# Will this change to a Trainium2 kernel pass its check?

The kernel runs 3 model parts in a row (nomic, lumina, bloom560) on the 8 cores of one Trainium2 chip. It is written with Tile and Bass and kept as a source tree under src/, which a build step joins into one file. The check builds it, runs it in the instruction-level simulator with the race detector on, and compares the outputs with a reference. The source before the change passes.

## The change

~~~diff
--- a/src/common/consts.py
+++ b/src/common/consts.py
@@ -24,7 +24,7 @@
     def __init__(self, nc, arena):
         table = nc.inline_tensor(_tables(), name="const_mats")
         mats = arena.tile("c_f32", [P, 4, P], F32)
-        nc.sync.dma_start(out=mats[:], in_=table[:, :, :])
+        nc.gpsimd.dma_start(out=mats[:], in_=table[:, :, :])
         low = self.low = arena.tile("c_bf", [P, 4, P], BF)
         nc.vector.tensor_copy(low[:], mats[:])
         self.ident_f = mats[:, 0, :]
--- a/src/lumina/attend.py
+++ b/src/lumina/attend.py
@@ -1,33 +1,14 @@
-from src.common import exchange, project
+from src.common import exchange
 from src.common.attention import Attention, Block, halves
 from src.common.kinds import ALU, BF, P
-from src.lumina.config import BLOCK, COLS, HALF_CHUNKS, HEADS, QUERY_BLOCKS, SCALE, TILES, TOKENS
-from src.lumina.fold import V
+from src.lumina.config import BLOCK, HEADS, QUERY_BLOCKS, SCALE, TOKENS
 def _store(send, top, q0, w):
     good, _ = halves(top)
     out = send[good, q0 // BLOCK : (q0 + w) // BLOCK, :]
     cut = lambda x: x.rearrange("p (s n) -> p s n", n=BLOCK)
     return lambda vector, mix, inv: vector.tensor_tensor(out, cut(mix), cut(inv), ALU.mult)
-def _values(x, wf, ones, bv, v, t0):
-    def fill(att, i):
-        nc, pipe, ps = att.nc, att.pipe, att.mix[i % 2]
-        pipe.wait("tensor", att.free.get(("mix", i % 2)))
-        view = ps[:, : 2 * COLS].rearrange("p (t e) -> p t e", e=COLS)
-        for t in range(2):
-            pairs = [(x[:, t0 + t, c, :], wf[:, c, V]) for c in range(HALF_CHUNKS)]
-            last = project.accumulate(nc, view[:, t, :], pairs + [(ones, bv)])
-        pipe.wait("scalar", pipe.mark("tensor", last))
-        v4 = v[:, t0 : t0 + 2].rearrange("p t h n -> p t (h n)")
-        nc.scalar.copy(v[:, t0 : t0 + 2, 0:3:2, 0:64], view.rearrange("p t (h e) -> p t h e", e=64)[:, :, 0:3:2, :])
-        done = pipe.mark("scalar", nc.scalar.copy(v4[:, :, 192:256], view[:, :, 64:128]))
-        att.free["mix", i % 2] = done
-        return done
-    return fill
-def attend(nc, tc, arena, pipe, consts, q, k, x, wf, bv):
+def attend(nc, tc, arena, pipe, consts, q, k, v):
     send = [arena.tile(f"l_send{h}", [P if h == 1 else 64, 8, BLOCK], BF) for h in range(HEADS)]
-    v = arena.tile("l_v", [P, TILES, HEADS, 128], BF)
-    for h in range(HEADS):
-        nc.vector.memset(v[:, :, h, 0:64] if h == 1 else v[:, :, h, 64:128], 1.0)
     att = Attention(arena, pipe, consts, "l", TOKENS, TOKENS, SCALE)
     blocks = [
         Block(q[h], k[h], lambda t, h=h: v[:, t, h, :], q0, w, h != 1, _store(send[h], h != 1, q0, w), send[h])
@@ -35,10 +16,9 @@
     ]
     pipe.begin()
     with tc.tile_critical(name="l_att", done=pipe.done):
-        att.run(blocks, [_values(x, wf, consts.ones_b[0:1, :], bv[0:1, :], v, t0) for t0 in range(0, TILES, 2)])
-        pipe.close(att.tiles() + [(v, ("tensor", "scalar")), (x, ("tensor",)), (wf, ("tensor",)), (bv, ("tensor",)),
-                                  (consts.ones_b, ("tensor",)), *[(t, ("tensor", "vector")) for t in q],
-                                  *[(t, ("tensor",)) for t in k]], att.stored.values())
+        att.run(blocks, [])
+        pipe.close(att.tiles() + [(v, ("tensor",)), *[(t, ("tensor", "vector")) for t in q], *[(t, ("tensor",)) for t in k]],
+                   att.stored.values())
     recv = [arena.tile(f"l_recv{i}", [P if i == 0 else 64, 8, BLOCK], BF) for i in range(2)]
     parts = [(recv[1][:], send[2][:]), (recv[0][0:64], send[0][:]), (recv[0][64:128], send[1][64:128])]
     exchange.all_to_all(tc, parts, "R p S n -> S p R n")
--- a/src/lumina/plan.py
+++ b/src/lumina/plan.py
@@ -20,13 +20,13 @@
     Buf("l_mod0b", CHUNKS * 2, "n.ffn", "n.rest"),
     Buf("l_mod0w", CHUNKS * 256, "n.ffn", "n.rest"),
     *[Buf(f"l_w{h}", HALF_CHUNKS * 3 * COLS * 2, "n.mix", "n.rest") for h in range(2)],
-    Buf("l_wf", HALF_CHUNKS * 3 * COLS * 2, "n.ffn", "l.att"),
+    Buf("l_wf", HALF_CHUNKS * 3 * COLS * 2, "n.ffn", "l.qkv"),
     Buf("l_fold", 2 * 3 * COLS * 4, "n.ffn", "n.ffn"),
     Buf("l_bqk", 3 * 4, "n.ffn", "l.qkv"),
-    Buf("l_bv", COLS * 2, "n.ffn", "l.att"),
+    Buf("l_bv", COLS * 2, "n.ffn", "l.qkv"),
     Buf("l_hat", HALF_CHUNKS * BLOCK * 2, "l.in", "l.in"),
     Buf("l_xn", HALF_CHUNKS * BLOCK * 2, "l.in", "l.qkv"),
-    Buf("l_xall", 8 * HALF_CHUNKS * BLOCK * 2, "l.in", "l.att"),
+    Buf("l_xall", 8 * HALF_CHUNKS * BLOCK * 2, "l.in", "l.qkv"),
     *[Buf(f"l_{k}{i}", 512 * 2, "l.qkv", "l.qkv") for k in ("sq", "ta", "tb", "nrm") for i in range(2)],
     *[Buf(f"l_rms{i}", 512 * 4, "l.qkv", "l.qkv") for i in range(2)],
     *[Buf(f"l_{k}_{g}", TOKENS * 2, "n.ffn", "l.qkv") for k in ("cos", "sin") for g in ("q", "k", "qk")],
@@ -34,7 +34,7 @@
     Buf("l_swapped", 4 * 4, "n.ffn", "n.ffn"),
     Buf("l_eps", 4, "n.in", "l.qkv"),
     *[Buf(f"l_{k}{h}", TOKENS * 2, "l.qkv", "l.att") for k in "qk" for h in range(HEADS)],
-    Buf("l_v", TILES * HEADS * 256, "l.att", "l.att"),
+    Buf("l_v", TILES * HEADS * 256, "l.qkv", "l.att"),
     *attention.bufs(Buf, "l", TOKENS, TOKENS, "l.att", "l.att"),
     *[Buf(f"l_send{i}", 8 * BLOCK * 2, "l.att", "l.mix") for i in range(3)],
     *[Buf(f"l_recv{i}", 8 * BLOCK * 2, "l.att", "l.mix") for i in range(2)],
--- a/src/lumina/qkv.py
+++ b/src/lumina/qkv.py
@@ -1,9 +1,16 @@
+from src.common import project
 from src.common.kinds import ACT, ALU, BF, EXP_SET, F32, P
-from src.lumina.config import BLOCK, EPS, HALF_CHUNKS, HEADS, TOKENS
+from src.lumina.config import BLOCK, COLS, EPS, HALF_CHUNKS, HEADS, TOKENS
+from src.lumina.fold import V
 TILES = ((1, "k"), (0, "q"), (2, "qk"))
 class Heads:
-    def __init__(self, nc, arena, pipe, consts, x, wf, bias, tables):
-        self.nc, self.pipe, self.consts, self.x, self.wf, self.bias, self.tables = nc, pipe, consts, x, wf, bias, tables
+    def __init__(self, nc, arena, pipe, consts, x, fold, tables):
+        self.nc, self.pipe, self.consts, self.x, self.tables = nc, pipe, consts, x, tables
+        self.wf, self.bias, self.bv = fold.out, fold.bias, fold.bv
+        self.v = arena.tile("l_v", [P, TOKENS // P, HEADS, 128], BF)
+        for h in range(HEADS):
+            nc.vector.memset(self.v[:, :, h, 0:64] if h == 1 else self.v[:, :, h, 64:128], 1.0)
+        self.pv = arena.bank("qk3", [P, 2, COLS])
         self.q, self.k = ([arena.tile(f"l_{key}{h}", [P, TOKENS], BF) for h in range(HEADS)] for key in "qk")
         for tile in self.q + self.k:
             nc.gpsimd.memset(tile[64:128, :], 0.0)
@@ -14,7 +21,7 @@
         pair = lambda key, dtype: [arena.tile(f"l_{key}{i}", [P, 512], dtype) for i in range(2)]
         self.sq, self.nrm, self.a, self.b = (pair(key, BF) for key in ("sq", "nrm", "ta", "tb"))
         self.rms = pair("rms", F32)
-        self.ps = [arena.bank(f"qk{i}", [P, 512]) for i in range(4)]
+        self.ps = [arena.bank(f"qk{i}", [P, 512]) for i in range(3)]
         self.ms, self.turn = ([arena.bank(f"{key}{i}", [P, 512]) for i in range(2)] for key in ("ms", "turn"))
         self.homes = {"k": self.k[0:2], "q": self.q[0:2], "qk": (self.q[2], self.k[2])}
         self.units = [(at, gain, b) for at, gain in TILES for b in range(2)]
@@ -23,14 +30,24 @@
         return self.marks.get((what, u))
     def project(self, u):
         at, _, b = self.units[u]
-        self.pipe.wait("tensor", self.at("normed", u - 4))
-        out = self.ps[u % 4][:].rearrange("p (r n) -> p r n", n=BLOCK)
+        self.pipe.wait("tensor", self.at("normed", u - 3))
+        out = self.ps[u % 3][:].rearrange("p (r n) -> p r n", n=BLOCK)
         for c in range(HALF_CHUNKS):
             last = self.nc.tensor.matmul(out, self.wf[:, c, 128 * at : 128 * at + 128], self.x[:, 4 * b : 4 * b + 4, c, :],
                                          start=c == 0, stop=c == HALF_CHUNKS - 1)
         self.pipe.wait("scalar", self.pipe.mark("tensor", last), self.at("ms", u - 2))
-        one = self.nc.scalar.activation(self.sq[u % 2][:], self.ps[u % 4][:], ACT.Square, bias=self.bias[:, at : at + 1])
+        one = self.nc.scalar.activation(self.sq[u % 2][:], self.ps[u % 3][:], ACT.Square, bias=self.bias[:, at : at + 1])
         self.marks["sq", u] = self.pipe.mark("scalar", one)
+    def values(self, t0):
+        nc, pipe, v = self.nc, self.pipe, self.v
+        pipe.wait("tensor", self.at("v", t0 - 2))
+        for t in range(2):
+            pairs = [(self.x[:, t0 + t, c, :], self.wf[:, c, V]) for c in range(HALF_CHUNKS)]
+            last = project.accumulate(nc, self.pv[:, t, :], pairs + [(self.consts.ones_b[0:1, :], self.bv[0:1, :])])
+        pipe.wait("scalar", pipe.mark("tensor", last))
+        parts = self.pv[:].rearrange("p t (h e) -> p t h e", e=64)
+        nc.scalar.copy(v[:, t0 : t0 + 2, 0:3:2, 0:64], parts[:, :, 0:3:2, :])
+        self.marks["v", t0] = pipe.mark("scalar", nc.scalar.copy(v[:, t0 : t0 + 2, 1, 64:128], parts[:, :, 1, :]))
     def norm(self, u):
         nc, pipe, i = self.nc, self.pipe, u % 2
         pipe.wait("tensor", self.marks["sq", u], self.at("ln", u - 2))
@@ -41,7 +58,7 @@
         pipe.wait("vector", pipe.mark("scalar", nc.scalar.activation(self.rms[i][:], self.rms[i][:], ACT.Exp, scale=-0.5)))
         pipe.wait("vector", self.at("cos", u - 2), self.at("turned", u - 2))
         at = self.units[u][0]
-        one = nc.vector.scalar_tensor_tensor(self.nrm[i][:], self.ps[u % 4][:], self.bias[:, at : at + 1], self.rms[i][:], ALU.add, ALU.mult)
+        one = nc.vector.scalar_tensor_tensor(self.nrm[i][:], self.ps[u % 3][:], self.bias[:, at : at + 1], self.rms[i][:], ALU.add, ALU.mult)
         self.marks["normed", u] = pipe.mark("vector", one)
     def rotate(self, u):
         nc, pipe, i = self.nc, self.pipe, u % 2
@@ -71,13 +88,16 @@
                     self.rotate(s - 2)
                 if 0 <= s - 1 < n:
                     self.norm(s - 1)
+                if 2 <= s < 2 + TOKENS // P // 2:
+                    self.values(2 * (s - 2))
             tables = [t for pair in self.tables.values() for t in pair]
             self.pipe.close(
                 [(t, ("vector",)) for t in self.q + self.k + tables + self.a + self.b]
                 + [(t, ("tensor", "scalar", "vector")) for t in self.ps] + [(t, ("tensor", "scalar")) for t in self.ms] + [(t, ("tensor", "vector")) for t in self.turn]
                 + [(t, ("scalar", "vector")) for t in self.rms] + [(t, ("tensor", "scalar")) for t in self.sq]
                 + [(t, ("tensor", "vector")) for t in self.nrm]
+                + [(self.v, ("scalar",)), (self.pv, ("tensor", "scalar")), (self.bv, ("tensor",)), (self.consts.ones_b, ("tensor",))]
                 + [(self.x, ("tensor",)), (self.wf, ("tensor",)), (self.consts.low, ("tensor",)), (self.bias, ("scalar", "vector")), (self.eps, ("scalar",))]
             )
-        return self.q, self.k
+        return self.q, self.k, self.v
 
--- a/src/nomic/mix.py
+++ b/src/nomic/mix.py
@@ -6,12 +6,13 @@
         for r in range(8):
             last = nc.tensor.matmul(ps[:, n0 : n0 + n], mix[:, r, :], wo[:, r, n0 : n0 + n], start=r == 0, stop=r == 7)
     return last
-def normed(nc, arena, tag, ps, x):
-    n = x.shape[0]
-    z = arena.tile(tag + "_z", [n, DIM], F32)
+def statistics(nc, arena, tag, ps, x):
+    z = arena.tile(tag + "_z", [x.shape[0], DIM], F32)
     nc.vector.tensor_tensor(z[:], ps, x, ALU.add)
-    hat = arena.tile(tag + "_hat", [n, DIM], BF)
-    norm.row_norm(nc, arena, tag + "_ln", z[:], DIM, EPS, hat[:])
+    return z, *norm.row_stats(nc, arena, tag + "_ln", z[:], DIM, EPS)
+def normed(nc, arena, tag, z, mean, rstd):
+    hat = arena.tile(tag + "_hat", [z.shape[0], DIM], BF)
+    nc.vector.tensor_scalar(hat[:], z[:], mean, rstd, ALU.subtract, ALU.mult)
     return hat
 def turned(nc, arena, consts, tag, hat, cols):
     x1t = arena.tile(tag + "_x1t", [P, CHUNKS, hat.shape[0]], BF)
--- a/src/nomic/rest.py
+++ b/src/nomic/rest.py
@@ -5,9 +5,10 @@
 class Rest:
     def __init__(self, nc, arena, consts, blocks):
         self.nc, self.arena, self.consts, self.blocks = nc, arena, consts, blocks
-    def normed(self, ps, x):
-        self.hat = mix_mod.normed(self.nc, self.arena, "nr", ps, x)
+    def statistics(self, ps, x):
+        self.stats = mix_mod.statistics(self.nc, self.arena, "nr", ps, x)
     def turned(self, cols, rows):
+        self.hat = mix_mod.normed(self.nc, self.arena, "nr", *self.stats)
         self.x1t = mix_mod.turned(self.nc, self.arena, self.consts, "nr", self.hat, cols)
         self.x1 = mix_mod.scaled(self.nc, self.arena, "nr", self.hat, rows)
     def gate_up(self):
--- a/src/schedule.py
+++ b/src/schedule.py
@@ -43,11 +43,12 @@
         tc.manual_schedule(engines={ENG.PE, ENG.Activation, ENG.DVE}),
     ):
         arena = Arena(tc, sbuf, psum, BUFS, BANKS, STAGES)
-        _layers(nc, tc, arena, stream_mod.Stream(tc, arena), consts_mod.Consts(nc, arena), Pipe(tc, "att"), ins, outs)
-def _layers(nc, tc, arena, stream, consts, pipe, ins, outs):
+        stream = stream_mod.Stream(tc, arena)
+        tiles = n_inputs.load_x(nc, arena, stream, ins)
+        _layers(nc, tc, arena, stream, consts_mod.Consts(nc, arena), Pipe(tc, "att"), ins, outs, tiles)
+def _layers(nc, tc, arena, stream, consts, pipe, ins, outs, tiles):
     scope = nc.named_scope
     with scope("n_in"):
-        tiles = n_inputs.load_x(nc, arena, stream, ins)
         raw = n_inputs.load_heads(arena, stream, ins)
         tables = n_inputs.load_tables(arena, stream, ins)
         own_mod = l_mod.OwnPart(nc, arena, stream, ins)
@@ -77,10 +78,11 @@
         blocks = pages.load()
         rest = Rest(nc, arena, consts, blocks)
         project.keep_warm(nc, arena, consts, "turned", 12)
-        hat = n_mix.normed(nc, arena, "n", ps[:, : n_config.DIM], own[:])
+        stats = n_mix.statistics(nc, arena, "n", ps[:, : n_config.DIM], own[:])
+        rest.statistics(ps_rest[:, : n_config.DIM], own_rest[:])
+        nc.scalar.preload_act_table_set(SILU_SET)
+        hat = n_mix.normed(nc, arena, "n", *stats)
         x1t = n_mix.turned(nc, arena, consts, "n", hat, n_cols)
-        rest.normed(ps_rest[:, : n_config.DIM], own_rest[:])
-        nc.scalar.preload_act_table_set(SILU_SET)
     with scope("n_ffn"):
         hooks = {3: lambda: rest.turned(n_cols, n_rows), **ahead.hooks()}
         x1 = n_mix.scaled(nc, arena, "n", hat, n_rows)
@@ -101,7 +103,7 @@
         y_rest = rest.finish(n_rows)
         gate_a = l_mod.gate(nc, arena, own_mod.every, "a", l_config.GATE_A)
     with scope("l_qkv"):
-        q, k = l_qkv.Heads(nc, arena, pipe, consts, x, fold.out, fold.bias, ahead.tables.out).run(tc)
+        q, k, v = l_qkv.Heads(nc, arena, pipe, consts, x, fold, ahead.tables.out).run(tc)
     wo = l_weights.out_pages(stream, ins)
     pages = stream_mod.Pages(l_weights.mlp_pages(stream, ins))
     pages.load(1)
@@ -112,7 +114,7 @@
             part.keep()
             part.send(x[:])
     with scope("l_att"):
-        recv = l_attend.attend(nc, tc, arena, pipe, consts, q, k, x, fold.out, fold.bv)
+        recv = l_attend.attend(nc, tc, arena, pipe, consts, q, k, v)
     with scope("b_keys"):
         cache.turn(nc, consts)
     with scope("l_mix"):
~~~

## Review

The diff moves the V projection from attend.py into Heads in src/lumina/qkv.py and asks the arena for a bank "qk3" of shape [P, 2, COLS], while the ring self.ps shrinks from four to three. This look follows from that hunk: in the unchanged file, which waits, marks and closing lists surround project, norm and rotate, and in which order do the steps of run issue them?

~~~text
$ cat -n src/lumina/qkv.py | sed -n '1,80p'
1	from src.common.kinds import ACT, ALU, BF, EXP_SET, F32, P
2	from src.lumina.config import BLOCK, EPS, HALF_CHUNKS, HEADS, TOKENS
3	TILES = ((1, "k"), (0, "q"), (2, "qk"))
4	class Heads:
5	    def __init__(self, nc, arena, pipe, consts, x, wf, bias, tables):
6	        self.nc, self.pipe, self.consts, self.x, self.wf, self.bias, self.tables = nc, pipe, consts, x, wf, bias, tables
7	        self.q, self.k = ([arena.tile(f"l_{key}{h}", [P, TOKENS], BF) for h in range(HEADS)] for key in "qk")
8	        for tile in self.q + self.k:
9	            nc.gpsimd.memset(tile[64:128, :], 0.0)
10	        for tile in self.k:
11	            nc.gpsimd.memset(tile[64:65, :], 1.0)
12	        self.eps = arena.tile("l_eps", [P, 1], F32)
13	        nc.gpsimd.memset(self.eps[:], EPS)
14	        pair = lambda key, dtype: [arena.tile(f"l_{key}{i}", [P, 512], dtype) for i in range(2)]
15	        self.sq, self.nrm, self.a, self.b = (pair(key, BF) for key in ("sq", "nrm", "ta", "tb"))
16	        self.rms = pair("rms", F32)
17	        self.ps = [arena.bank(f"qk{i}", [P, 512]) for i in range(4)]
18	        self.ms, self.turn = ([arena.bank(f"{key}{i}", [P, 512]) for i in range(2)] for key in ("ms", "turn"))
19	        self.homes = {"k": self.k[0:2], "q": self.q[0:2], "qk": (self.q[2], self.k[2])}
20	        self.units = [(at, gain, b) for at, gain in TILES for b in range(2)]
21	        self.marks = {}
22	    def at(self, what, u):
23	        return self.marks.get((what, u))
24	    def project(self, u):
25	        at, _, b = self.units[u]
26	        self.pipe.wait("tensor", self.at("normed", u - 4))
27	        out = self.ps[u % 4][:].rearrange("p (r n) -> p r n", n=BLOCK)
28	        for c in range(HALF_CHUNKS):
29	            last = self.nc.tensor.matmul(out, self.wf[:, c, 128 * at : 128 * at + 128], self.x[:, 4 * b : 4 * b + 4, c, :],
30	                                         start=c == 0, stop=c == HALF_CHUNKS - 1)
31	        self.pipe.wait("scalar", self.pipe.mark("tensor", last), self.at("ms", u - 2))
32	        one = self.nc.scalar.activation(self.sq[u % 2][:], self.ps[u % 4][:], ACT.Square, bias=self.bias[:, at : at + 1])
33	        self.marks["sq", u] = self.pipe.mark("scalar", one)
34	    def norm(self, u):
35	        nc, pipe, i = self.nc, self.pipe, u % 2
36	        pipe.wait("tensor", self.marks["sq", u], self.at("ln", u - 2))
37	        self.marks["ms", u] = pipe.mark("tensor", nc.tensor.matmul(self.ms[i][:], self.consts.head_mean, self.sq[i][:], start=True, stop=True))
38	        pipe.wait("scalar", self.marks["ms", u], self.at("normed", u - 2))
39	        self.marks["ln", u] = pipe.mark("scalar", nc.scalar.activation(self.rms[i][:], self.ms[i][:], ACT.Ln, bias=self.eps[:]))
40	        pipe.wait("scalar", self.marks["ln", u])
41	        pipe.wait("vector", pipe.mark("scalar", nc.scalar.activation(self.rms[i][:], self.rms[i][:], ACT.Exp, scale=-0.5)))
42	        pipe.wait("vector", self.at("cos", u - 2), self.at("turned", u - 2))
43	        at = self.units[u][0]
44	        one = nc.vector.scalar_tensor_tensor(self.nrm[i][:], self.ps[u % 4][:], self.bias[:, at : at + 1], self.rms[i][:], ALU.add, ALU.mult)
45	        self.marks["normed", u] = pipe.mark("vector", one)
46	    def rotate(self, u):
47	        nc, pipe, i = self.nc, self.pipe, u % 2
48	        _, gain, b = self.units[u]
49	        span = slice(512 * b, 512 * b + 512)
50	        cos, sin = self.tables[gain]
51	        pipe.wait("tensor", self.marks["normed", u], self.at("sin", u - 2))
52	        self.marks["turned", u] = pipe.mark("tensor", nc.tensor.matmul(self.turn[i][:], self.consts.turn_pair, self.nrm[i][:], start=True, stop=True))
53	        pipe.wait("vector", self.marks["normed", u])
54	        self.marks["cos", u] = pipe.mark("vector", nc.vector.tensor_tensor(self.a[i][:], self.nrm[i][:], cos[:, span], ALU.mult))
55	        pipe.wait("vector", self.marks["turned", u])
56	        self.marks["sin", u] = pipe.mark("vector", nc.vector.tensor_tensor(self.b[i][:], self.turn[i][:], sin[:, span], ALU.mult))
57	        pipe.wait("vector", self.marks["sin", u])
58	        for h, home in enumerate(self.homes[gain]):
59	            rows = slice(64 * h, 64 * h + 64)
60	            last = nc.vector.tensor_tensor(home[0:64, span], self.a[i][rows], self.b[i][rows], ALU.add)
61	        pipe.mark("vector", last)
62	    def run(self, tc):
63	        n = len(self.units)
64	        self.pipe.begin()
65	        with tc.tile_critical(name="l_qkv", done=self.pipe.done):
66	            self.nc.scalar.preload_act_table_set(EXP_SET)
67	            for s in range(n + 2):
68	                if s < n:
69	                    self.project(s)
70	                if 0 <= s - 2 < n:
71	                    self.rotate(s - 2)
72	                if 0 <= s - 1 < n:
73	                    self.norm(s - 1)
74	            tables = [t for pair in self.tables.values() for t in pair]
75	            self.pipe.close(
76	                [(t, ("vector",)) for t in self.q + self.k + tables + self.a + self.b]
77	                + [(t, ("tensor", "scalar", "vector")) for t in self.ps] + [(t, ("tensor", "scalar")) for t in self.ms] + [(t, ("tensor", "vector")) for t in self.turn]
78	                + [(t, ("scalar", "vector")) for t in self.rms] + [(t, ("tensor", "scalar")) for t in self.sq]
79	                + [(t, ("tensor", "vector")) for t in self.nrm]
80	                + [(self.x, ("tensor",)), (self.wf, ("tensor",)), (self.consts.low, ("tensor",)), (self.bias, ("scalar", "vector")), (self.eps, ("scalar",))]
~~~

Lines 25 to 45 show that slot u of the ring is rewritten after the mark "normed", and lines 67 to 73 show norm trailing project by one step, so with three slots "normed" of u - 3 is marked before project(u). The diff asks arena.bank and arena.tile for placements by name. Which lines of src/ define Arena, Pipe, bank and the bank table, and which names of banks lie in it?

~~~text
$ grep -rnE 'class Arena|class Pipe|def (bank|tile|wait|mark|close|begin|done)\b|BANKS|class (Bank|Buf)|"qk|"mix|Bank\(|const_mats|class (Stream|Pages)' src
src/main.py:5:        **{f"nomic_w_{k}": (None, FOUR) for k in "qkv"},
src/bloom560/inputs.py:43:        stream.load(self.wqkv, [(self.wqkv[:, i], _wide(ins, "w_" + key)) for i, key in enumerate("qkv")])
src/schedule.py:2:from src.banks import BANKS, STAGES
src/schedule.py:45:        arena = Arena(tc, sbuf, psum, BUFS, BANKS, STAGES)
src/banks.py:4:BANKS = {
src/banks.py:5:    "xt": Banks(0, 1, 2), "qk": Banks(2, 1, 2), "turn": Banks(4, 1, 2), "vec": Banks(6, 1, 1), "mod": Banks(7, 1, 1),
src/banks.py:6:    **{f"{key}{i}": Banks(at, 1, 1) for key, places in (("ms", (0, 1)), ("qk", (2, 3, 6, 7)), ("turn", (4, 5)))
src/banks.py:9:    "mix0": Banks(6, 1, 1), "mix1": Banks(7, 1, 1),
src/banks.py:12:    "mix_out0": Banks(0, 1, 1), "mix_out1": Banks(1, 1, 1), "mix_out2": Banks(2, 1, 1),
src/common/norm.py:16:    def close(self, eps):
src/common/arena.py:3:class Buf(NamedTuple):
src/common/arena.py:8:class Banks(NamedTuple):
src/common/arena.py:37:class Arena:
src/common/arena.py:43:    def tile(self, name, shape, dtype, bufs=1):
src/common/arena.py:45:    def bank(self, name, shape, dtype=F32):
src/common/pipe.py:2:class Pipe:
src/common/pipe.py:7:    def begin(self):
src/common/pipe.py:11:    def mark(self, engine, inst):
src/common/pipe.py:15:    def wait(self, engine, *marks):
src/common/pipe.py:20:    def close(self, tiles, early=()):
src/common/stream.py:5:class Stream:
src/common/stream.py:32:class Pages:
src/common/consts.py:25:        table = nc.inline_tensor(_tables(), name="const_mats")
src/common/attention.py:21:        self.mix = [arena.bank(f"mix{i}", [P, 512]) for i in range(2)]
src/common/attention.py:103:            pipe.wait("tensor", made, *((self.free.get(("mix", i % 2)), self.values) if t == 0 else ()))
src/common/attention.py:121:            self.free["mix", i % 2] = self.free["inv", i % 2] = last
src/nomic/inputs.py:15:    parts = [(raw[:, i], ins[f"nomic_w_{k}"].rearrange("(p c) n -> p c n", p=P)) for i, k in enumerate("qkv")]
src/nomic/attend.py:27:        pipe.wait("tensor", att.free.get(("mix", i % 2)))
src/nomic/attend.py:35:        att.free["mix", i % 2] = done
src/nomic/qkv.py:21:        ps = self.arena.bank("qk", [P, w])
src/lumina/mix.py:14:        ps = arena.bank(f"mix_out{g}", [P, 512])
src/lumina/tables.py:4:GAINS = ("q", "k", "qk")
src/lumina/plan.py:32:    *[Buf(f"l_{k}_{g}", TOKENS * 2, "n.ffn", "l.qkv") for k in ("cos", "sin") for g in ("q", "k", "qk")],
src/lumina/plan.py:36:    *[Buf(f"l_{k}{h}", TOKENS * 2, "l.qkv", "l.att") for k in "qk" for h in range(HEADS)],
src/lumina/fold.py:11:    def begin(self, scale, shift, shift_wide):
src/lumina/weights.py:10:            for i, k in enumerate("qkv")
src/lumina/attend.py:14:        pipe.wait("tensor", att.free.get(("mix", i % 2)))
src/lumina/attend.py:23:        att.free["mix", i % 2] = done
src/lumina/qkv.py:3:TILES = ((1, "k"), (0, "q"), (2, "qk"))
src/lumina/qkv.py:7:        self.q, self.k = ([arena.tile(f"l_{key}{h}", [P, TOKENS], BF) for h in range(HEADS)] for key in "qk")
(43 lines in all)
~~~

The hits place "qk" rings at banks 2, 3, 6 and 7 in src/banks.py line 6, so "qk3" is bank 7, and "mix0" and "mix1" at 6 and 7. Line 103 of src/common/attention.py makes the tensor engine wait on self.values, while the diff now passes an empty list of fillers to att.run. What does run do with an empty list, where is self.values set, and which reads of v remain ordered?

~~~text
$ cat -n src/common/attention.py | sed -n '62,141p'
62	        for t in range(n):
63	            last = nc.tensor.matmul(ps[64:65, t * P : (t + 1) * P], low[:, t : t + 1], self.consts.ident, start=True, stop=True)
64	        turned = self.free["low", i % 2] = pipe.mark("tensor", last)
65	        engine = "vector" if self.single else "scalar"
66	        copy = nc.vector.tensor_copy if self.single else nc.scalar.copy
67	        pipe.wait(engine, turned)
68	        self.ready = self.free["st", slot] = pipe.mark(engine, copy(b.q[64:65, b.q0 : b.q0 + b.w], ps[64:65, : b.w]))
69	    def next_st(self):
70	        slot = self.n_st % 2
71	        self.n_st += 1
72	        self.pipe.wait("tensor", self.free.get(("st", slot)))
73	        return slot, self.st[slot]
74	    def block(self, i, blocks, units, after):
75	        nc, pipe, tiles, b = self.nc, self.pipe, self.nk // P, blocks[i]
76	        mix, prob, slots = self.mix[i % 2], self.prob[i % 2], []
77	        mine, later = units.get(i + 1, []), units.get(i + 2, [])
78	        def scores(t):
79	            slot, ps = self.next_st()
80	            pipe.wait("tensor", self.ready)
81	            one = nc.tensor.matmul(ps[:, : b.w], b.k[:, t * P : (t + 1) * P], b.q[:, b.q0 : b.q0 + b.w], start=True, stop=True)
82	            slots.append((slot, pipe.mark("tensor", one)))
83	        def take(these, n):
84	            for _ in range(min(n, len(these))):
85	                these.pop(0)()
86	        def due(t):
87	            n, steps = len(mine) + sum(taken), tiles - 2
88	            return min(n, -(-(t + 1) * n // steps)) - sum(taken)
89	        taken = []
90	        scores(0)
91	        scores(1)
92	        for t in range(tiles):
93	            slot, done = slots[t]
94	            pipe.wait("scalar", done, self.free.get(("prob", i % 2)) if t == 0 else None)
95	            made = pipe.mark("scalar", nc.scalar.activation(prob[:, t, : b.w], self.st[slot][:, : b.w], ACT.Exp, scale=self.scale))
96	            self.free["st", slot] = made
97	            if t == 2 and after:
98	                after()
99	            if t == tiles - 1 and i + 1 < len(blocks):
100	                self.rows(i + 1, blocks[i + 1])
101	            if t + 2 < tiles:
102	                scores(t + 2)
103	            pipe.wait("tensor", made, *((self.free.get(("mix", i % 2)), self.values) if t == 0 else ()))
104	            last = nc.tensor.matmul(mix[:, : b.w], b.v(t), prob[:, t, : b.w], start=t == 0, stop=t == tiles - 1)
105	            n = due(t)
106	            take(mine, n)
107	            taken.append(n)
108	        self.free["prob", i % 2] = pipe.mark("tensor", last)
109	        take(later, LEAD)
110	        return self.inverse(i, b)
111	    def inverse(self, i, b):
112	        nc, pipe = self.nc, self.pipe
113	        good, sums = halves(b.top)
114	        mix, inv = self.mix[i % 2], self.inv[i % 2]
115	        pipe.wait("scalar", self.free["prob", i % 2], self.free.get(("inv", i % 2)))
116	        pipe.wait("scalar", pipe.mark("scalar", nc.scalar.activation(inv[good, : b.w], mix[sums, : b.w], ACT.Ln)))
117	        made = pipe.mark("scalar", nc.scalar.activation(inv[good, : b.w], inv[good, : b.w], ACT.Exp, scale=-1.0))
118	        def store():
119	            pipe.wait("vector", made)
120	            last = pipe.mark("vector", b.store(nc.vector, mix[good, : b.w], inv[good, : b.w]))
121	            self.free["mix", i % 2] = self.free["inv", i % 2] = last
122	            self.stored[id(b.home)] = (b.home, last)
123	        return store
124	    def run(self, blocks, fillers):
125	        self.nc.scalar.preload_act_table_set(EXP_SET)
126	        self.values, after = None, None
127	        units = {i: self.score_units(i, b) for i, b in enumerate(blocks)}
128	        first = units.pop(0)
129	        for n in range(max(len(first), len(fillers))):
130	            if n < len(fillers):
131	                self.values = fillers[n](self, n)
132	            if n < len(first):
133	                first[n]()
134	        self.rows(0, blocks[0])
135	        for _ in range(min(LEAD, len(units[1]))):
136	            units[1].pop(0)()
137	        for i in range(len(blocks)):
138	            after = self.block(i, blocks, units, after)
139	        after()
140	def bufs(make, tag, nk, chunk, first, last):
141	    out = [make(f"{tag}_prob{i}", nk // P * 1024, first, last) for i in range(2)]
~~~

With an empty list the loop of lines 129 to 133 issues the score units alone and self.values stays None, so line 103 waits on made and the mix mark only; reads of v then rest on whatever the arena and Tile order across the two critical sections. This follows from class Arena at src/common/arena.py line 37: how are names placed in SBUF and PSUM, and what hands a slot from one tile to the next?

~~~text
$ cat -n src/common/arena.py | sed -n '1,60p'
1	from typing import NamedTuple
2	from src.common.kinds import BANK, F32
3	class Buf(NamedTuple):
4	    name: str
5	    nbytes: int
6	    first: str
7	    last: str
8	class Banks(NamedTuple):
9	    first: int
10	    size: int
11	    slots: int
12	ORDERS = (
13	    lambda size, life: (-size,),
14	    lambda size, life: (-size * life,),
15	    lambda size, life: (-life, -size),
16	    lambda size, life: (-(size > 4096), -life, -size),
17	)
18	def layout(bufs, stages, limit):
19	    when = {s: i for i, s in enumerate(stages)}
20	    spans = [(b.name, -(-b.nbytes // 64) * 64, when[b.first], when[b.last]) for b in bufs]
21	    assert len({s[0] for s in spans}) == len(spans) and all(lo <= hi for _, _, lo, hi in spans)
22	    best, least = None, limit + 1
23	    for order in ORDERS:
24	        placed, top = [], 0
25	        for name, size, lo, hi in sorted(spans, key=lambda s: (order(s[1], s[3] - s[2] + 1), s)):
26	            spot = 0
27	            for start, end in sorted((s, s + n) for _, s, n, l, h in placed if l <= hi and h >= lo):
28	                if start - spot >= size:
29	                    break
30	                spot = max(spot, end)
31	            placed.append((name, spot, size, lo, hi))
32	            top = max(top, spot + size)
33	        if top < least:
34	            best, least = {name: spot for name, spot, *_ in placed}, top
35	    assert best is not None, f"the plan does not fit in {limit} bytes"
36	    return best
37	class Arena:
38	    def __init__(self, tc, sbuf, psum, bufs, banks, stages):
39	        self.tc, self.nc, self._sbuf, self._psum = tc, tc.nc, sbuf, psum
40	        self.at = layout(bufs, stages, tc.nc.sbuf_bytes_remaining - 1024)
41	        self.size = {b.name: b.nbytes for b in bufs}
42	        self.banks = banks
43	    def tile(self, name, shape, dtype, bufs=1):
44	        return self._sbuf.tile(list(shape), dtype, name=name, tag=name, bufs=bufs, offset=self.at[name])
45	    def bank(self, name, shape, dtype=F32):
46	        first, size, slots = self.banks[name]
47	        full = [*shape]
48	        return self._psum.tile(full, dtype, name=name, tag=f"{name}_{size}", bufs=slots, offset=first * BANK,
49	                               padded_shape=None)
~~~

The same lines of src/common/attention.py call pipe.wait and pipe.mark, and the diff shows a pipe.close in each of the two sections, and the grep put class Pipe at src/common/pipe.py line 2. This look follows from the changed lists handed to pipe.close: does wait skip None, which semaphores count the marks, and what do the pairs of tile and engines in close lead to?

~~~text
$ cat -n src/common/pipe.py | sed -n '1,50p'
1	ENGINES = ("tensor", "vector", "scalar", "gpsimd")
2	class Pipe:
3	    def __init__(self, tc, name):
4	        self.nc = tc.nc
5	        self.sems = {e: tc.alloc_semaphore(f"{name}_{e}") for e in ENGINES}
6	        self.begin()
7	    def begin(self):
8	        self.count = dict.fromkeys(ENGINES, 0)
9	        self.seen = {e: dict.fromkeys(ENGINES, 0) for e in ENGINES}
10	        self.done = {}
11	    def mark(self, engine, inst):
12	        inst.then_inc(self.sems[engine], 1)
13	        self.count[engine] += 1
14	        return engine, self.count[engine]
15	    def wait(self, engine, *marks):
16	        for mark in marks:
17	            if mark is not None and self.seen[engine][mark[0]] < mark[1]:
18	                getattr(self.nc, engine).wait_ge(self.sems[mark[0]], mark[1])
19	                self.seen[engine][mark[0]] = mark[1]
20	    def close(self, tiles, early=()):
21	        for engine in ENGINES:
22	            mine = [tile[:] for tile, engines in tiles if engine in engines]
23	            if self.count[engine]:
24	                self.done[(self.sems[engine], self.count[engine])] = mine
25	        for tile, (engine, count) in early:
26	            self.done.setdefault((self.sems[engine], count), []).append(tile[:])
~~~

The arena takes a tile's offset from a layout of sizes and stage spans and a bank's offset from the bank table, and the pipe skips None and counts marks on one semaphore for each engine; the arena itself orders no slot, which leaves that to Tile. The diff's last hunk of src/schedule.py shows part.send(x[:]) just before attend, while the plan now ends l_xall at "l.qkv". What stands between Heads.run and attend?

~~~text
$ cat -n src/schedule.py | sed -n '44,123p'
44	    ):
45	        arena = Arena(tc, sbuf, psum, BUFS, BANKS, STAGES)
46	        _layers(nc, tc, arena, stream_mod.Stream(tc, arena), consts_mod.Consts(nc, arena), Pipe(tc, "att"), ins, outs)
47	def _layers(nc, tc, arena, stream, consts, pipe, ins, outs):
48	    scope = nc.named_scope
49	    with scope("n_in"):
50	        tiles = n_inputs.load_x(nc, arena, stream, ins)
51	        raw = n_inputs.load_heads(arena, stream, ins)
52	        tables = n_inputs.load_tables(arena, stream, ins)
53	        own_mod = l_mod.OwnPart(nc, arena, stream, ins)
54	        own_mod.load()
55	        wo = n_weights.out_page(stream, ins)
56	        pages = stream_mod.Pages(n_weights.mlp_pages(stream, ins))
57	        pages.load(8)
58	    with scope("n_qkv"):
59	        heads = n_qkv.Heads(nc, arena, consts)
60	        heads.run(tiles, raw, tables)
61	    with scope("n_in"):
62	        own, own_rest = n_inputs.load_own(nc, arena, consts, ins)
63	        n_rows = n_inputs.load_rows(nc, arena, ins)
64	        n_cols, l_vecs = n_inputs.load_columns(nc, arena, ins), l_mod.load_vectors(nc, arena, ins)
65	    with scope("n_att"):
66	        recv = n_attend.attend(nc, tc, arena, pipe, consts, heads.q, heads.k, heads.xt, heads.sel)
67	    with scope("l_ahead"):
68	        n_cols, l_vecs = n_cols.turn(consts), l_vecs.turn(consts)
69	        own_mod.multiply(l_vecs, (0, 1))
70	    with scope("n_mix"):
71	        ps, ps_rest = arena.bank("acc6", [P, 1024]), arena.bank("r_acc", [n_config.REST, 1024])
72	        n_mix.project_mix(nc, ps, recv[:, :, 0 : n_config.MAIN], wo)
73	        n_mix.project_mix(nc, ps_rest, recv[:, :, n_config.MAIN :], wo)
74	        own_mod.load()
75	        fold = l_fold.Fold(nc, arena, l_weights.load_qkv(stream, ins))
76	        ahead = l_ahead.Ahead(nc, tc, arena, consts, own_mod, fold, l_tables.load(arena, stream, ins), l_vecs)
77	        blocks = pages.load()
78	        rest = Rest(nc, arena, consts, blocks)
79	        project.keep_warm(nc, arena, consts, "turned", 12)
80	        hat = n_mix.normed(nc, arena, "n", ps[:, : n_config.DIM], own[:])
81	        x1t = n_mix.turned(nc, arena, consts, "n", hat, n_cols)
82	        rest.normed(ps_rest[:, : n_config.DIM], own_rest[:])
83	        nc.scalar.preload_act_table_set(SILU_SET)
84	    with scope("n_ffn"):
85	        hooks = {3: lambda: rest.turned(n_cols, n_rows), **ahead.hooks()}
86	        x1 = n_mix.scaled(nc, arena, "n", hat, n_rows)
87	        acc = arena.bank("acc6", [P, 1024])
88	        glu.run(nc, arena, "n", "n_glu", x1t[:].unsqueeze(1), blocks, len(blocks), [(acc, slice(0, n_config.MAIN), 1)], n_config.DIM, hooks=hooks)
89	    with scope("n_rest"):
90	        rest.gate_up()
91	    with scope("n_ln2"):
92	        y = arena.tile("n_y", [P, n_config.DIM], BF)
93	        n_mix.last_norm(nc, arena, "n", acc[:, : n_config.DIM], x1, n_rows, y[:])
94	    with scope("l_in"):
95	        x = l_normed.normed_input(nc, tc, arena, consts, y)
96	        stream.hold(x[:])
97	    with scope("n_rest"):
98	        rest.activate()
99	        ahead.fold.biases()
100	        rest.down()
101	        y_rest = rest.finish(n_rows)
102	        gate_a = l_mod.gate(nc, arena, own_mod.every, "a", l_config.GATE_A)
103	    with scope("l_qkv"):
104	        q, k = l_qkv.Heads(nc, arena, pipe, consts, x, fold.out, fold.bias, ahead.tables.out).run(tc)
105	    wo = l_weights.out_pages(stream, ins)
106	    pages = stream_mod.Pages(l_weights.mlp_pages(stream, ins))
107	    pages.load(1)
108	    cache = b_cache.Keys(arena, stream, ins["bloom560_k_past"])
109	    with scope("n_out"):
110	        n_out = [Gather(tc, f"n_out_{i}", t) for i, t in enumerate((y, y_rest))]
111	        for part in n_out:
112	            part.keep()
113	            part.send(x[:])
114	    with scope("l_att"):
115	        recv = l_attend.attend(nc, tc, arena, pipe, consts, q, k, x, fold.out, fold.bv)
116	    with scope("b_keys"):
117	        cache.turn(nc, consts)
118	    with scope("l_mix"):
119	        x2, both = l_mix.run(nc, arena, consts, recv, wo, gate_a, y, ahead.scale_m, ahead.mod)
120	        l_mlp.swap_tokens(tc, both)
121	        stream.hold(both[:, 1])
122	        pages.load(2)
123	    with scope("b_ahead"):
~~~

Between Heads.run and attend lines 105 to 113 of src/schedule.py issue out_pages, pages.load(1), cache Keys and the two Gather sends with x; the functions behind them are still unseen. The diff also keeps rest's z and statistics until hook 3 of n_ffn. This look follows from both: which banks and stages share places, and which spans have the nr_ and n_ tiles?

~~~text
$ grep -rnE 'Banks\(|Bank\(|STAGES =|"n\.(in|mix|ffn)", ?"|Buf\(f?"(nr|\{t|n_(z|ln|hat|y|x1))|\{tag\}|row_stats|"nr"' src
src/schedule.py:36:PAGES = [Buf("page", stream_mod.PAGES * stream_mod.PAGE, "n.in", "b.ffn")]
src/banks.py:2:STAGES = ["n.in", "n.qkv", "n.att", "n.mix", "n.ffn", "n.ln2", "l.in", "n.rest", "l.qkv", "l.att", "l.mix", "l.ffn",
src/banks.py:5:    "xt": Banks(0, 1, 2), "qk": Banks(2, 1, 2), "turn": Banks(4, 1, 2), "vec": Banks(6, 1, 1), "mod": Banks(7, 1, 1),
src/banks.py:6:    **{f"{key}{i}": Banks(at, 1, 1) for key, places in (("ms", (0, 1)), ("qk", (2, 3, 6, 7)), ("turn", (4, 5)))
src/banks.py:8:    "score0": Banks(0, 2, 1), "score1": Banks(2, 2, 1), "st0": Banks(4, 1, 1), "st1": Banks(5, 1, 1),
src/banks.py:9:    "mix0": Banks(6, 1, 1), "mix1": Banks(7, 1, 1),
src/banks.py:10:    "acc6": Banks(0, 2, 1), "r_acc": Banks(2, 2, 1), "turned": Banks(6, 1, 1), "l_turned": Banks(6, 1, 2), "n_glu": Banks(4, 1, 2),
src/banks.py:11:    "r_glu0": Banks(2, 1, 1), "r_glu1": Banks(3, 1, 1), "r_glu2": Banks(4, 1, 1),
src/banks.py:12:    "mix_out0": Banks(0, 1, 1), "mix_out1": Banks(1, 1, 1), "mix_out2": Banks(2, 1, 1),
src/banks.py:13:    "acc": Banks(0, 3, 1), "acc_other": Banks(3, 3, 1), "glu": Banks(6, 1, 2), "glu2": Banks(3, 1, 1), "glu3": Banks(4, 1, 1),
src/banks.py:14:    "kt": Banks(3, 1, 2), "b_vec": Banks(0, 1, 1), "bq": Banks(0, 1, 1), "bv": Banks(1, 1, 1), "bs": Banks(2, 1, 1), "bn": Banks(3, 1, 1),
src/banks.py:15:    "bt": Banks(4, 1, 1), "bm": Banks(5, 1, 1), "stat": Banks(6, 1, 2),
src/common/norm.py:22:def row_stats(nc, arena, tag, x, d, eps):
src/common/norm.py:27:    mean, rstd = row_stats(nc, arena, tag, x, d, eps)
src/common/arena.py:8:class Banks(NamedTuple):
src/common/consts.py:17:    Buf("c_f32", 4 * P * 4, "n.in", "b.ffn"),
src/common/consts.py:18:    Buf("c_bf", 4 * P * 2, "n.in", "b.ffn"),
src/common/consts.py:19:    Buf("c_mask", 8, "n.in", "b.ffn"),
src/common/consts.py:20:    Buf("c_ones_f", P * 4, "n.in", "b.ffn"),
src/common/consts.py:21:    Buf("c_ones_b", P * 2, "n.in", "b.ffn"),
src/common/rope.py:5:        nat = arena.tile(f"{tag}_{key}_nat", [P, tokens // P, 32], BF)
src/common/rope.py:12:        self.wide = [arena.tile(f"{tag}_{key}_wide", [P, self.near, P], BF) for key in ("cos", "sin")]
src/common/rope.py:13:        self.tables = [arena.tile(f"{tag}_{key}", [P, self.near * P], BF) for key in ("cos", "sin")]
src/common/attention.py:22:        self.prob = [arena.tile(f"{tag}_prob{i}", [P, nk // P, 512], BF) for i in range(2)]
src/common/attention.py:23:        self.inv = [arena.tile(f"{tag}_inv{i}", [P, 512], F32) for i in range(2)]
src/common/attention.py:141:    out = [make(f"{tag}_prob{i}", nk // P * 1024, first, last) for i in range(2)]
src/common/attention.py:142:    out += [make(f"{tag}_inv{i}", 2048, first, last) for i in range(2)]
src/nomic/mix.py:30:    mean, rstd = norm.row_stats(nc, arena, tag + "_ln", z[:], DIM, EPS)
src/nomic/plan.py:6:    *[Buf(f"n_x{t}", 2 * DIM * 2, "n.in", "n.qkv") for t in range(0, TILES, 2)],
src/nomic/plan.py:7:    Buf("n_xt", CHUNKS * TOKENS * 2, "n.in", "n.att"),
src/nomic/plan.py:14:    *[Buf(f"n_{k}_nat", TILES * 32 * 2, "n.in", "n.qkv") for k in ("cos", "sin")],
src/nomic/plan.py:15:    *[Buf(f"n_{k}_wide", TILES * 256, "n.in", "n.qkv") for k in ("cos", "sin")],
src/nomic/plan.py:16:    *[Buf(f"n_{k}", TOKENS * 2, "n.in", "n.qkv") for k in ("cos", "sin")],
src/nomic/plan.py:17:    Buf("n_wqkv", 3 * CHUNKS * 192 * 2, "n.in", "n.qkv"),
src/nomic/plan.py:18:    Buf("n_wsel", 3 * CHUNKS * 128 * 2, "n.in", "n.att"),
src/nomic/plan.py:29:    Buf("n_z", DIM * 4, "n.mix", "n.mix"),
src/nomic/plan.py:30:    Buf("n_z2", DIM * 4, "n.ln2", "n.ln2"),
src/nomic/plan.py:31:    Buf("n_hat", DIM * 2, "n.mix", "n.ln2"),
src/nomic/plan.py:32:    Buf("n_x1t", CHUNKS * 256, "n.mix", "n.ffn"),
src/nomic/plan.py:33:    Buf("n_x1", DIM * 4, "n.mix", "n.ln2"),
(78 lines in all)
~~~

The grep shows "n_z" ending at "n.mix", "r_acc" at banks 2 and 3, "mod" at 7 and st0, st1 at 4 and 5, but its forty lines stop before the nr_ spans of src/nomic/plan.py. The diff makes rest.turned, run as hook 3 of n_ffn, read nr's z, mean and rstd and allocate its hat. Until which stage do these tiles own their bytes?

~~~text
$ cat -n src/nomic/plan.py | sed -n '19,70p'
19	    *[Buf(f"n_{k}", n * 512 * 2, "n.qkv", "n.qkv") for k, n in (("raw", 4), ("ta", 2), ("tb", 2))],
20	    Buf("n_qall", TOKENS * 2, "n.qkv", "n.qkv"),
21	    Buf("n_q0", TOKENS * 2, "n.qkv", "n.att"),
22	    Buf("n_q1", TOKENS, "n.qkv", "n.att"),
23	    Buf("n_k0", TOKENS * 2, "n.qkv", "n.att"),
24	    Buf("n_k1", TOKENS * 2, "n.qkv", "n.att"),
25	    Buf("n_v", TILES * 2 * 128 * 2, "n.att", "n.att"),
26	    *attention.bufs(Buf, "n", TOKENS, KEY_CHUNK, "n.att", "n.att"),
27	    *[Buf(f"n_send{i}", 8 * BLOCK * 2, "n.att", "n.mix") for i in range(2)],
28	    Buf("n_recv", 8 * BLOCK * 2, "n.att", "n.mix"),
29	    Buf("n_z", DIM * 4, "n.mix", "n.mix"),
30	    Buf("n_z2", DIM * 4, "n.ln2", "n.ln2"),
31	    Buf("n_hat", DIM * 2, "n.mix", "n.ln2"),
32	    Buf("n_x1t", CHUNKS * 256, "n.mix", "n.ffn"),
33	    Buf("n_x1", DIM * 4, "n.mix", "n.ln2"),
34	    Buf("n_y", DIM * 2, "n.ln2", "l.mix"),
35	    *glu.bufs(Buf, "n", MAIN, 1, "n.ffn", "n.ffn"),
36	    *row_bufs(Buf, "n_ln", "n.mix", "n.ln2"),
37	    Buf("nr_z", DIM * 4, "n.mix", "n.ffn"),
38	    Buf("nr_z2", DIM * 4, "n.rest", "n.rest"),
39	    Buf("nr_hat", DIM * 2, "n.mix", "n.ffn"),
40	    Buf("nr_x1t", CHUNKS * REST * 2, "n.mix", "n.rest"),
41	    Buf("nr_x1", DIM * 4, "n.mix", "n.rest"),
42	    Buf("nr_act", 2 * 8 * REST * 2, "n.rest", "n.rest"),
43	    Buf("nr_hid", HID_TILES * REST * 2, "n.rest", "n.rest"),
44	    Buf("nr_down", CHUNKS * REST * 2, "n.rest", "n.rest"),
45	    Buf("nr_y", DIM * 2, "n.rest", "l.att"),
46	    *row_bufs(Buf, "nr_ln", "n.mix", "n.rest"),
47	]
~~~

Lines 37, 39 and 46 of src/nomic/plan.py keep nr_z and nr_hat to n.ffn and the nr_ln rows to n.rest, so hook 3 reads bytes that the layout still reserves. Line 113 of src/schedule.py hands x to Gather.send after the last stage that l_xall now has. This look follows from class Gather, imported there, and stream.hold(x[:]): where are these defined, and which lines touch their argument?

~~~text
$ grep -rnE 'class Gather|def (send|keep|hold|load|all_to_all|_ready|begin)|hold\(|\.send\(|gate|after|critical|from_|gpsimd\.|sync\.|priority|Semaphore|semaphore' src/common
src/common/pipe.py:5:        self.sems = {e: tc.alloc_semaphore(f"{name}_{e}") for e in ENGINES}
src/common/pipe.py:7:    def begin(self):
src/common/stream.py:8:        self.sems = [tc.alloc_semaphore(f"load{i}") for i in range(DEPTH)]
src/common/stream.py:10:    def load(self, tile, parts, queue="sync"):
src/common/stream.py:14:        with self.tc.tile_critical(done={(sem, 16 * len(parts)): [tile[:], *(ap.tensor.ap() for ap in self.behind)]}):
src/common/stream.py:21:    def hold(self, *aps):
src/common/stream.py:35:    def load(self, n=None):
src/common/project.py:11:def keep_warm(nc, arena, consts, bank, n):
src/common/consts.py:27:        nc.sync.dma_start(out=mats[:], in_=table[:, :, :])
src/common/consts.py:34:        rank = nc.sync.partition_id()
src/common/consts.py:35:        nc.sync.dma_start(out=self.mask[:], in_=masks[bass.ds(rank, 1), :].squeeze(0).partition_broadcast(P))
src/common/consts.py:36:        self.pid = nc.gpsimd.partition_id()
src/common/rope.py:2:def load_tables(arena, stream, tag, cos, sin, tokens, queue="sync"):
src/common/vectors.py:15:                    nc.gpsimd.dma_start(out=home, in_=part.rearrange("(a e) -> a e", a=1))
src/common/vectors.py:17:                nc.gpsimd.dma_start(out=self.rows[start : start + rows, :], in_=vec.rearrange("(c p) -> c p", p=P))
src/common/vectors.py:28:    nc.gpsimd.dma_start(out=out[:], in_=vec.rearrange("(a n) -> a n", a=1).squeeze(0).partition_broadcast(P))
src/common/attention.py:50:            best = self.nc.vector.reduce_max(out, ps[:, : self.chunk], AX.X, negate=True)
src/common/attention.py:74:    def block(self, i, blocks, units, after):
src/common/attention.py:97:            if t == 2 and after:
src/common/attention.py:98:                after()
src/common/attention.py:126:        self.values, after = None, None
src/common/attention.py:138:            after = self.block(i, blocks, units, after)
src/common/attention.py:139:        after()
src/common/exchange.py:8:def all_to_all(tc, pairs, pattern):
src/common/glu.py:6:def products(nc, ps, x, gate, up, cols, part=None):
src/common/glu.py:8:    for i, w in enumerate((gate, up)):
src/common/glu.py:42:                    gate, up, _ = blocks[i // TILES]
src/common/glu.py:43:                    products(nc, ps, x, gate, up, slice(i % TILES * P, (i % TILES + 1) * P), part)
src/common/gather.py:7:class Gather:
src/common/gather.py:14:    def keep(self):
src/common/gather.py:19:    def send(self, behind, first=0, end=None):
src/common/gather.py:23:            tc.issue_after(pool.keepalive_nop([pool.lower_ap(behind)]).ins),
src/common/gather.py:39:        first = 1 - (sync.partition_id() + 7) // 8
src/common/gather.py:47:            sync.dma_start(out=out[r * self.rows : (r + 1) * self.rows, :], in_=src)
~~~

The grep pointed to src/common/gather.py lines 19 to 23, where send gives x to a keepalive_nop on the pool, and to src/common/stream.py lines 14 and 21, where a load's done list names the tensors held in self.behind. Both follow from x in the diff's l_xall hunk. What does a load after hold wait for, on which semaphore, and does it keep x in use?

~~~text
$ cat -n src/common/stream.py | sed -n '1,50p'
1	from src.common.kinds import BF, P
2	PAGE = 12288
3	PAGES = 9
4	DEPTH = 12
5	class Stream:
6	    def __init__(self, tc, arena):
7	        self.tc, self.nc, self.arena = tc, tc.nc, arena
8	        self.sems = [tc.alloc_semaphore(f"load{i}") for i in range(DEPTH)]
9	        self.turn, self.behind = 0, []
10	    def load(self, tile, parts, queue="sync"):
11	        engine = getattr(self.nc, queue)
12	        sem = self.sems[self.turn % DEPTH]
13	        self.turn += 1
14	        with self.tc.tile_critical(done={(sem, 16 * len(parts)): [tile[:], *(ap.tensor.ap() for ap in self.behind)]}):
15	            if self.behind:
16	                engine.keepalive_nop([engine.lower_ap(ap) for ap in self.behind])
17	                self.behind = []
18	            for to, src in parts:
19	                engine.dma_start(out=to, in_=src).then_inc(sem, 16)
20	        return tile
21	    def hold(self, *aps):
22	        self.behind = list(aps)
23	    def blank(self):
24	        return self.arena.tile("page", [P, PAGE // 2], BF, bufs=PAGES)
25	    def page(self, *views):
26	        page, at, out = self.blank(), 0, []
27	        for (c, n), _ in views:
28	            out.append(page[:, at : at + c * n].rearrange("p (c n) -> p c n", c=c))
29	            at += c * n
30	        self.load(page, [(ap, src) for ap, (_, src) in zip(out, views)])
31	        return out
32	class Pages:
33	    def __init__(self, loads):
34	        self.loads, self.blocks, self.result = loads, [], None
35	    def load(self, n=None):
36	        while n is None or n > 0:
37	            try:
38	                got = next(self.loads)
39	            except StopIteration as end:
40	                self.result = end.value
41	                break
42	            if got is not None:
43	                self.blocks.append(got)
44	            n = None if n is None else n - 1
45	        return self.result
46	    def __getitem__(self, i):
47	        self.load(max(0, i + 1 - len(self.blocks)))
48	        return self.blocks[i]
~~~

Lines 14 to 17 of src/common/stream.py list x only in the first load after hold, and src/common/gather.py line 23 adds a pool nop on x. Both come after qkv, and the old att section listed x again, while the new one does not. Both sections count on the same Pipe semaphores. How does Tile count a semaphore named in done across sections?

~~~text
$ grep -rnE 'done(=|:|\[| map| sem|_sem)|`done`|manual_sem|critical.*(sem|clear|wait|reset|done)|(clear|reset)[a-z_]*.*(critical|waiter|consumer)|issue_after|keepalive_nop' docs
(library or docs, not printed)
~~~

Docs 02-tile.md, lines 86 to 177, showed that done values count from a section's entry, that sections may share a semaphore, and that a tile under several keys waits for all keys. From the diff's mean and rstd: what does row_norm do with row_stats' results?

~~~text
$ grep -rnE 'rstd|\bmean\b|behind|pool\b|ones_b|critical|def (tiles|accumulate|row_)|start=|\(t, \(|self\.(st|mix|prob|low)\b.*=' src/common
src/common/norm.py:22:def row_stats(nc, arena, tag, x, d, eps):
src/common/norm.py:26:def row_norm(nc, arena, tag, x, d, eps, out):
src/common/norm.py:27:    mean, rstd = row_stats(nc, arena, tag, x, d, eps)
src/common/norm.py:28:    nc.vector.tensor_scalar(out, x, mean, rstd, ALU.subtract, ALU.mult)
src/common/norm.py:29:def row_bufs(make, tag, first, last):
src/common/norm.py:32:    ones = consts.ones_f if exact else consts.ones_b
src/common/norm.py:35:        nc.tensor.matmul(total[:], ones[:], x[:, c, :], start=c == 0, stop=c == chunks - 1)
src/common/norm.py:36:    mean = arena.tile(tag + "_mean", [P, n], F32)
src/common/norm.py:37:    nc.vector.tensor_scalar_mul(mean[:], total[:], 1.0 / (chunks * P))
src/common/norm.py:39:    nc.vector.tensor_tensor(cen[:], x, mean[:].unsqueeze(1).to_broadcast([P, chunks, n]), ALU.subtract)
src/common/norm.py:44:        nc.tensor.matmul(var[:], consts.ones_b[:], sq[:, c, :], start=c == 0, stop=c == chunks - 1)
src/common/norm.py:45:    rstd = arena.tile(tag + "_rstd", [P, n], F32)
src/common/norm.py:46:    nc.vector.tensor_scalar(rstd[:], var[:], 1.0 / (chunks * P), eps, ALU.mult, ALU.add)
src/common/norm.py:47:    rsqrt(nc, rstd[:])
src/common/norm.py:48:    return cen, rstd
src/common/norm.py:50:    cen, rstd = center_scale(nc, arena, consts, tag, x, chunks, n, eps, exact)
src/common/norm.py:52:    nc.vector.tensor_tensor(cen[:], cen[:], rstd[:].unsqueeze(1).to_broadcast([P, chunks, n]), ALU.mult)
src/common/norm.py:58:        make(tag + "_rstd", n * 4, first, last),
src/common/stream.py:9:        self.turn, self.behind = 0, []
src/common/stream.py:14:        with self.tc.tile_critical(done={(sem, 16 * len(parts)): [tile[:], *(ap.tensor.ap() for ap in self.behind)]}):
src/common/stream.py:15:            if self.behind:
src/common/stream.py:16:                engine.keepalive_nop([engine.lower_ap(ap) for ap in self.behind])
src/common/stream.py:17:                self.behind = []
src/common/stream.py:22:        self.behind = list(aps)
src/common/project.py:1:def accumulate(nc, ps, pairs):
src/common/project.py:4:        last = nc.tensor.matmul(ps, lhsT, rhs, start=i == 0, stop=i == len(pairs) - 1)
src/common/project.py:14:        nc.tensor.matmul(ps[:], consts.ident, consts.low[:].rearrange("p m n -> p (m n)"), start=True, stop=True)
src/common/consts.py:21:    Buf("c_ones_b", P * 2, "n.in", "b.ffn"),
src/common/consts.py:28:        low = self.low = arena.tile("c_bf", [P, 4, P], BF)
src/common/consts.py:38:        self.ones_b = arena.tile("c_ones_b", [P, P], BF)
src/common/consts.py:40:        nc.vector.memset(self.ones_b[:], 1.0)
src/common/rope.py:34:    nc.tensor.matmul(ps[:], consts_turn, raw, start=True, stop=True)
src/common/attention.py:20:        self.st = [arena.bank(f"st{i}", [P, 512]) for i in range(2)]
src/common/attention.py:21:        self.mix = [arena.bank(f"mix{i}", [P, 512]) for i in range(2)]
src/common/attention.py:22:        self.prob = [arena.tile(f"{tag}_prob{i}", [P, nk // P, 512], BF) for i in range(2)]
src/common/attention.py:26:        self.low = arena.tile(tag + "_low", [P, 2, 4], BF)
src/common/attention.py:30:    def tiles(self):
src/common/attention.py:32:        out = [(t, ("tensor", "vector")) for t in self.score] + [(t, ("tensor", "scalar")) for t in self.prob]
src/common/attention.py:34:        out += [(t, all3) for t in self.mix] + [(t, ("vector", "scalar")) for t in self.inv]
src/common/attention.py:46:                    ps[:, j : j + n], b.q[:, b.q0 + t * P : b.q0 + (t + 1) * P], b.k[:, k0 : k0 + n], start=True, stop=True
(49 lines in all)
~~~

The last result showed row_norm in src/common/norm.py lines 26 to 28 doing the same subtract and multiply with mean and rstd that the new normed does; it did not print Gather.send beyond the earlier line 23. Slot release inside Tile, packing and the pool's order stay open in part. Does the check of the changed kernel agree with passes?

## Verdict

1. The change moves V into the qkv section, shrinks the qk ring to three slots, ends x, wf and bv at "l.qkv", delays rest's normalisation, and moves constants to a GpSimd DMA.
2. Ring: project(u) waits for "normed" of u - 3. Lines 67 to 73 of src/lumina/qkv.py issue norm(s - 1) at step s, so that mark exists.
3. Bank 7: "qk3" belongs to pv. values waits for the previous copy mark, and the scalar engine waits for the matmul mark. mix1 shares bank 7; pv is listed under tensor and scalar in close.
4. V: run formerly set self.values; now it stays None. The done list names v under scalar, and docs 02-tile.md line 147 finishes tiles by their keys. The ones memset precedes the section on the vector engine.
5. Shared semaphores: values count from section entry by the same line. x is still read by the first load after hold and by the pool nop, both traced before attend; no cycle was seen, but Gather was not read in full.
6. Rest: src/nomic/plan.py lines 37, 39 and 46 keep nr_z, nr_hat and nr_ln through n.ffn. The arithmetic equals row_norm.
7. Open: packing after l_v's earlier start, and the GpSimd DMA order. The heaviest risk is x's bytes reused in attention while its late readers are pending; Tile likely orders this.

Forecast: passes.

## The check

~~~text
tile_stack_nomic_lumina_bloom560.py: 45 modules, 1843 lines
Relative error of output 0 in the simulator: 3.917e-03
Relative error of output 1 in the simulator: 4.542e-03
Relative error of output 2 in the simulator: 5.939e-03
1 passed
~~~

## What the pass rests on

The check of the changed kernel agrees with passes: the three relative errors lie between 3.9e-03 and 6.0e-03. The diff writes each pair of V tiles into the single tile pv, and the mark "v" of the previous pair is the wait for its copies. Does the race detector report an unordered access to that bank when the tensor engine's wait on that mark is taken away?

pv is one PSUM tile in bank 7, rewritten by the tensor engine for each pair of V tiles and emptied by two scalar copies. The wait on mark "v" of t0 - 2 holds the next matmuls until those copies end. The other tensor waits in the next step name sq and ln, whose scalar work precedes the copies in issue order, and the vector marks normed and sin, so they do not cover them. Without the wait the matmuls should overwrite pv during or before the copies, likely a data race.

~~~diff
--- a/src/lumina/qkv.py
+++ b/src/lumina/qkv.py
@@ -40,7 +40,6 @@
         self.marks["sq", u] = self.pipe.mark("scalar", one)
     def values(self, t0):
         nc, pipe, v = self.nc, self.pipe, self.v
-        pipe.wait("tensor", self.at("v", t0 - 2))
         for t in range(2):
             pairs = [(self.x[:, t0 + t, c, :], self.wf[:, c, V]) for c in range(HALF_CHUNKS)]
             last = project.accumulate(nc, self.pv[:, t, :], pairs + [(self.consts.ones_b[0:1, :], self.bv[0:1, :])])
~~~

The build should succeed, and the race detector likely stops the run with RaceCondition on the PSUM tile qk3, between a tensor matmul of values and a scalar copy of the previous pair.

~~~text
tile_stack_nomic_lumina_bloom560.py: 45 modules, 1842 lines
E   concourse.bass_interp.WorkerRaceCondition: Worker process crashed during simulation: 1 (exit code 1), 2 (exit code 1), 3 (exit code 1), 4 (exit code 1), 5 (exit code 1), 6 (exit code 1), 7 (exit code 1), 8 (exit code 1)
E   Worker 1 raised bass_rust.PsumBankConflict: PSUM bank conflict (core 0): PE WRITE(qk3_2480) and the earlier Activation READ(qk3_2480) both use PSUM bank 7, partitions 0-31, and nothing orders them: the earlier instruction is Activation instruction #158 and engine PE is only synchronized with Activation instructions through #156. Two engines may not access one 2048-byte PSUM bank within the same 32-partition quadrant at the same time, reads included and whether or not their bytes overlap (here partitions 0-127 on Activation and 0-127 on PE): the bank is one single-ported RAM per partition and the hardware does not arbitrate. On trn2 the NEFF runs to completion and NRT reports TRAINIUM_NC_ERROR_TYPE_PSUM_COLLISION (NRT_EXEC_COMPLETED_WITH_ERR, code 1004), a colliding read can return corrupted data and a colliding Activation or DVE write is mostly dropped; measured for every pairing of a PE write, an Activation read or write and a DVE read or write in one block, clean across quadrants and across banks. Order the two with a semaphore wait, or put them on different banks. (neuron-cc's
E   Prior Instruction I-2583 : ACT TensorCopy out=[dt.bfloat16@l_v_2476_set+192:[[3072, 128], [384, 2], [1, 64]]] in=[dt.float32@qk3_2480_set+64:[[384, 128], [192, 2], [1, 64]]]  update:S[att_scalar]++1 layer=timed_kernel/l_qkv
E   Current Instruction I-2610 :  PE Matmult out=[dt.float32@qk3_2480_set:[[384, 128], [1, 192]]] in=[dt.bfloat16@l_wf_1727_set+384:[[3456, 128], [1, 192]], dt.bfloat16@l_xall_2222_set+1536:[[6144, 128], [1, 128]]] start_tensor_calc=True stop_tensor_calc=False tile_size=(128, 128) tile_position=(0, 0)  layer=timed_kernel/l_qkv
E   Prior READ AP: PhysicalAccessPattern(ap=[[384, 128], [192, 2], [1, 64]], offset=64, dtype=dt.float32, dynamic_ap_info=None, memref='qk3_2480', memsetref='qk3_2480_set', shape_register=None, bass_ap=None)
E   Current WRITE AP: PhysicalAccessPattern(ap=[[384, 128], [1, 192]], offset=0, dtype=dt.float32, dynamic_ap_info=None, memref='qk3_2480', memsetref='qk3_2480_set', shape_register=None, bass_ap=None)
E   Prior Instruction Traceback:
E     File "test_sim_stack_nomic_lumina_bloom560.py", line 1161, in test_tile_stack_nomic_lumina_bloom560
E       _rtest()
E     File "test_sim_stack_nomic_lumina_bloom560.py", line 867, in test_tile_stack_nomic_lumina_bloom560
E       _ret = tile_stack_nomic_lumina_bloom560_kernel(tc, ins, outs)
E     File "src/main.py:17, in tile_stack_nomic_lumina_bloom560_kernel
E       schedule__run(tc, ins, outs)
E     File "src/schedule.py:48, in schedule__run
E       schedule___layers(nc, tc, arena, stream, common_consts__Consts(nc, arena), common_pipe__Pipe(tc, "att"), ins, outs, tiles)
E     File "src/schedule.py:106, in schedule___layers
E       q, k, v = lumina_qkv__Heads(nc, arena, pipe, consts, x, fold, ahead.tables.out).run(tc)
E     File "src/lumina/qkv.py:91, in run
E       self.values(2 * (s - 2))
E     File "src/lumina/qkv.py:49, in values
E       self.marks["v", t0] = pipe.mark("scalar", nc.scalar.copy(v[:, t0 : t0 + 2, 1, 64:128], parts[:, :, 1, :]))
E   Current Instruction Traceback:
E     File "test_sim_stack_nomic_lumina_bloom560.py", line 1161, in test_tile_stack_nomic_lumina_bloom560
E       _rtest()
E     File "test_sim_stack_nomic_lumina_bloom560.py", line 867, in test_tile_stack_nomic_lumina_bloom560
E       _ret = tile_stack_nomic_lumina_bloom560_kernel(tc, ins, outs)
E     File "src/main.py:17, in tile_stack_nomic_lumina_bloom560_kernel
E       schedule__run(tc, ins, outs)
E     File "src/schedule.py:48, in schedule__run
E       schedule___layers(nc, tc, arena, stream, common_consts__Consts(nc, arena), common_pipe__Pipe(tc, "att"), ins, outs, tiles)
E     File "src/schedule.py:106, in schedule___layers
E       q, k, v = lumina_qkv__Heads(nc, arena, pipe, consts, x, fold, ahead.tables.out).run(tc)
E     File "src/lumina/qkv.py:91, in run
E       self.values(2 * (s - 2))
E     File "src/lumina/qkv.py:45, in values
E       last = common_project__accumulate(nc, self.pv[:, t, :], pairs + [(self.consts.ones_b[0:1, :], self.bv[0:1, :])])
E     File "src/common/project.py:4, in common_project__accumulate
E       last = nc.tensor.matmul(ps, lhsT, rhs, start=i == 0, stop=i == len(pairs) - 1)
E   (The other workers' errors are in this exception's `raised`, and on stderr.)
1 failed
~~~

## Why

In src/lumina/qkv.py the changed kernel writes each pair of V tiles into one PSUM tile, pv ("qk3", bank 7), and two scalar copies empty it into l_v. Before the next pair's matmuls, the tensor engine waits on att_scalar for mark "v" of t0 - 2, set by the second copy. The run without that wait failed on bank 7: a matmul write to qk3 was not ordered after that copy's read. It isolates this wait alone; the three-slot ring, x's shorter life and the delayed normalisation were not tested separately.

The forecast slipped in the error's name: worker 1 raised PsumBankConflict, inside a WorkerRaceCondition, not RaceCondition.

To carry away: in the passing versions the V matmuls waited for earlier V copies out of the same PSUM tile, and the version without that wait failed.

Read before the verdict: src/lumina/qkv.py:1-80, src/common/attention.py:62-141, src/common/arena.py:1-60, src/common/pipe.py:1-50, src/schedule.py:44-123, src/nomic/plan.py:19-70, src/common/stream.py:1-50.
